# Will this change to a Trainium2 kernel pass its check?

The kernel runs 3 model parts in a row (beit, dsv2, gptneo) on the 8 cores of one Trainium2 chip. It is written with Tile and Bass and kept as a source tree under src/, which a build step joins into one file. The check builds it, runs it in the instruction-level simulator with the race detector on, and compares the outputs with a reference. The source before the change passes.

## The change

~~~diff
--- a/src/beit/attention.py
+++ b/src/beit/attention.py
@@ -6,23 +6,25 @@
 def run(env, t):
     nc, sb = env.nc, env.sb
     here, start, pT = slice(t * 128, (t + 1) * 128), 384 - 128 * t, sb[f"beit.pT{t % 2}"]
-    turned = env.ps.take(TURN, (HEADS, TT, 128), BF)
+    lanes = [slice(h * DH, (h + 1) * DH) for h in range(HEADS)]
+    ps, inverse = [sb[f"beit.p{(2 * t + h) % 4}"] for h in range(HEADS)], []
     for h in range(HEADS):
-        lanes = slice(h * DH, (h + 1) * DH)
         s = env.ps.take(WIDE, (T,))
         accumulate(nc, s[:], [
             (env.k["flip"], sb["beit.bias"][:, h, start : start + T]),
-            (sb["beit.qT"][lanes, here], sb["beit.kT"][lanes, :]),
+            (sb["beit.qT"][lanes[h], here], sb["beit.kT"][lanes[h], :]),
         ])
-        p = sb[f"beit.p{(2 * t + h) % 4}"]
-        softmax.rows(env, p[:], s[:])
+        inverse.append(softmax.weights(env, ps[h][:], s[:]))
+    yield
+    turned = env.ps.take(TURN, (HEADS, TT, 128), BF)
+    for h in range(HEADS):
         for r in range(TT):
-            nc.tensor.transpose(turned[:, h, r, :], p[:, r * 128 : (r + 1) * 128], env.k["eye"])
+            nc.tensor.transpose(turned[:, h, r, :], ps[h][:, r * 128 : (r + 1) * 128], env.k["eye"])
         nc.scalar.copy(pT[:, h], turned[:, h])
+    yield
     mix = env.ps.take(SMALL, (128,))
     for h in range(HEADS):
-        lanes = slice(h * DH, (h + 1) * DH)
-        accumulate(nc, mix[lanes, :], [(sb["beit.v"][:, r, lanes], pT[:, h, r, :]) for r in range(TT)])
-    nc.vector.tensor_scalar(sb["beit.mixT"][:, t, :], mix[:], env.vec("beit.b_v"), None, ALU.add)
-    env.ex.swap(sb["beit.mix_all"][:, t], sb["beit.mixT"][:, t, :], "R p (S c) -> S p R c")
+        accumulate(nc, mix[:, lanes[h]], [(pT[:, h, r, :], sb["beit.v"][:, r, lanes[h]]) for r in range(TT)])
+        nc.vector.tensor_scalar(sb["beit.mix"][:, t, lanes[h]], mix[:, lanes[h]], inverse[h], None, ALU.mult)
+    env.ex.swap(sb["beit.mix_all"][:, t], sb["beit.mix"][:, t], "R (S t) c -> S (R t) c")
 
--- a/src/beit/config.py
+++ b/src/beit/config.py
@@ -9,13 +9,13 @@
 ORDER = (1, 2, 3, 0)
 SPEC = {
     "beit_w_q": (None, WAY8), "beit_w_k": (None, WAY8), "beit_w_v": (None, WAY8),
-    "beit_b_q": (WAY8,), "beit_b_k": (WAY8,), "beit_b_v": (WAY8,), "beit_pos_bias": (WAY8, None),
+    "beit_b_q": (WAY8,), "beit_b_k": (WAY8,), "beit_pos_bias": (WAY8, None),
     "beit_w_up": (None, WAY8), "beit_b_up": (WAY8,), "beit_w_down": (WAY8, None),
 }
 VECTORS = [
     *((n, f"beit_{n}", KT) for n in ("g_a", "b_a")),
-    *((n, f"beit_{n}", 1) for n in ("b_q", "b_k", "b_v")),
-    *((n, f"beit_{n}", KT) for n in ("b_o", "ls_a", "g_m", "b_m", "b_down", "ls_m")),
+    *((n, f"beit_{n}", 1) for n in ("b_q", "b_k")),
+    *((n, f"beit_{n}", KT) for n in ("b_v", "b_o", "ls_a", "g_m", "b_m", "b_down", "ls_m")),
     ("b_up", "beit_b_up", MT),
 ]
 
--- a/src/beit/ffn.py
+++ b/src/beit/ffn.py
@@ -2,6 +2,10 @@
 from src.common.banks import WIDE
 from src.common.matmul import accumulate
 from src.common.types import ACT
+def run(env, t):
+    up(env, t)
+    yield
+    down(env, t)
 def up(env, t):
     nc, sb, hid = env.nc, env.sb, env.sb[f"beit.hid{t % 2}"]
     acts = sb["beit.h2T_all"][:, t]
--- a/src/beit/finish.py
+++ b/src/beit/finish.py
@@ -8,6 +8,7 @@
     y = env.small.tile([128, KT, SHARE], F32, name="y")
     nc.vector.tensor_tensor(y[:], ps[:], env.vec.spread("beit.ls_m", SHARE), ALU.mult)
     nc.vector.tensor_tensor(sb["beit.yT"][:, t], y[:], sb["beit.base_m"][:, t], ALU.add)
+    yield
 def output(env):
     nc, sb = env.nc, env.sb
     flat, rows = sb["beit.y_flat"], sb["beit.y_rows"]
--- a/src/beit/plan.py
+++ b/src/beit/plan.py
@@ -17,7 +17,7 @@
     Buf("beit.bias", (HEADS, SPAN), BF, "start", "beit.attention"),
     *(Buf(f"beit.p{i}", (T,), BF, "beit.attention", "beit.attention") for i in range(4)),
     *(Buf(f"beit.pT{i}", (HEADS, TT, 128), BF, "beit.attention", "beit.attention") for i in range(2)),
-    Buf("beit.mixT", (TT, 128), BF, "beit.attention", "beit.attention"),
+    Buf("beit.mix", (TT, 128), BF, "beit.attention", "beit.attention"),
     Buf("beit.w_o", (8, D), BF, "start", "beit.ffn"),
     Buf("beit.x2T", (TT, KT, SHARE), F32, "beit.attention", "beit.ffn"),
     Buf("beit.base_m", (TT, KT, SHARE), F32, "beit.attention", "beit.ffn"),
@@ -29,7 +29,7 @@
     Buf("beit.yT", (TT, KT, SHARE), BF, "beit.ffn", "beit.output"),
     Buf("beit.y_flat", (KT, OWN), BF, "beit.output", "beit.output"),
     Buf("beit.y_rows", (D,), BF, "beit.output", "beit.output", OWN),
-    Buf("beit.mix_all", (TT, 8, SHARE), BF, "beit.qkv", "beit.ffn"),
+    Buf("beit.mix_all", (TT, 128), BF, "beit.qkv", "beit.ffn"),
     Buf("beit.h2T_all", (TT, 8, KT, SHARE), BF, "beit.qkv", "beit.ffn"),
     Buf("beit.parts", (TT, D), BF, "beit.qkv", "beit.ffn"),
 ]
--- a/src/beit/project.py
+++ b/src/beit/project.py
@@ -2,21 +2,27 @@
 from src.common import norms
 from src.common.banks import SMALL
 from src.common.matmul import accumulate
-from src.common.types import ALU, BF, SHARE
+from src.common.types import ALU, BF, F32, SHARE
 def run(env, t):
     nc, sb = env.nc, env.sb
     x2, own = sb["beit.x2T"][:, t], slice(t * SHARE, (t + 1) * SHARE)
     spread = lambda name: env.vec.spread(f"beit.{name}", SHARE)
+    turned = env.ps.take(SMALL, (8, SHARE), BF)
+    nc.tensor.transpose(turned[:], sb["beit.mix_all"][:, t], env.k["eye"])
+    mix = env.small.tile([128, 8, SHARE], BF, name="mixT")
+    nc.vector.tensor_tensor(mix[:], turned[:], spread("b_v"), ALU.add)
+    yield
     ps = env.ps.take(SMALL, (KT, SHARE))
     for m in range(KT):
-        accumulate(nc, ps[:, m, :], [(sb["beit.w_o"][:, r, m * 128 : (m + 1) * 128], sb["beit.mix_all"][:, t, r, :]) for r in range(8)])
+        accumulate(nc, ps[:, m, :], [(sb["beit.w_o"][:, r, m * 128 : (m + 1) * 128], mix[:, r, :]) for r in range(8)])
     nc.vector.tensor_tensor(x2, ps[:], spread("ls_a"), ALU.mult)
     nc.vector.tensor_tensor(x2, x2, sb["beit.base_a"][:, :, own], ALU.add)
     rounded = env.small.tile([128, KT, SHARE], BF, name="rounded")
     nc.scalar.copy(rounded[:], x2)
-    norms.columns_layer_norm(env, sb["beit.h2T"][:, t], x2, rounded[:], D, EPS, spread("g_m"), spread("b_m"))
+    yield
+    yield from norms.columns_layer_norm(env, sb["beit.h2T"][:, t], x2, rounded[:], D, EPS, spread("g_m"), spread("b_m"))
     env.ex.gather(sb["beit.h2T_all"][:, t], sb["beit.h2T"][:, t], "R p j t -> S p R j t")
-    base = sb["beit.base_m"][:, t]
-    nc.gpsimd.tensor_tensor(base, spread("b_down"), spread("ls_m"), ALU.mult)
-    nc.gpsimd.tensor_tensor(base, base, x2, ALU.add)
+    both = env.small.tile([128, KT], F32, name="bias_scale")
+    nc.vector.tensor_tensor(both[:], env.vec("beit.b_down"), env.vec("beit.ls_m"), ALU.mult)
+    nc.vector.tensor_tensor(sb["beit.base_m"][:, t], x2, both[:].unsqueeze(2).to_broadcast([128, KT, SHARE]), ALU.add)
 
--- a/src/common/norms.py
+++ b/src/common/norms.py
@@ -21,23 +21,23 @@
     _, blocks, n = x.shape
     ps = env.ps.take(SMALL, (n,))
     accumulate(env.nc, ps[:], [(env.k["ones"], x[:, j, :]) for j in range(blocks)])
-    return ps
+    return ps[:]
 def squares(env, x):
     sq = env.small.tile([128, *x.shape[1:]], BF, name="squares")
     env.nc.scalar.activation(sq[:], x, ACT.Square)
     return sq[:]
 def load_tables(env):
     env.nc.scalar.preload_act_table_set("natural_log_exp_and_others")
-def columns_rms(env, x, count, eps):
-    return rsqrt(env, column_sums(env, squares(env, x))[:], x.shape[2:], 1.0 / count, eps)
 def columns_layer_norm(env, out, x, bf, count, eps, gain, bias):
     nc, (_, blocks, n) = env.nc, x.shape
     over = lambda t: t[:].unsqueeze(1).to_broadcast([128, blocks, n])
     mean = env.small.tile([128, n], F32, name="mean")
-    nc.vector.tensor_scalar(mean[:], column_sums(env, bf)[:], 1.0 / count, None, ALU.mult)
+    nc.vector.tensor_scalar(mean[:], column_sums(env, bf), 1.0 / count, None, ALU.mult)
     c = env.small.tile([128, blocks, n], F32, name="centered")
     nc.vector.tensor_tensor(c[:], x, over(mean), ALU.subtract)
-    rstd = columns_rms(env, c[:], count, eps)
+    sq = squares(env, c[:])
+    yield
+    rstd = rsqrt(env, column_sums(env, sq), (n,), 1.0 / count, eps)
     nc.vector.tensor_tensor(c[:], c[:], over(rstd), ALU.mult)
     nc.vector.tensor_tensor(c[:], c[:], gain, ALU.mult)
     nc.vector.tensor_tensor(out, c[:], bias, ALU.add)
--- /dev/null
+++ b/src/common/order.py
@@ -0,0 +1,19 @@
+def run(*threads):
+    for thread in threads:
+        for _ in thread:
+            pass
+def pipeline(threads, lag=1):
+    active, threads, step = [], list(threads), 0
+    while active or threads:
+        if threads and step % lag == 0:
+            active.insert(0, threads.pop(0))
+        active = [t for t in active if next(t, active) is not active]
+        step += 1
+def weave(*threads):
+    active = list(threads)
+    while active:
+        active = [t for t in active if next(t, active) is not active]
+def chain(*threads):
+    for thread in threads:
+        yield from thread
+
--- a/src/common/softmax.py
+++ b/src/common/softmax.py
@@ -1,5 +1,5 @@
 from src.common.types import ACT, ALU, AX, F32
-def rows(env, out, s, scale=1.0):
+def weights(env, out, s, scale=1.0):
     nc, n = env.nc, s.shape[0]
     top = env.small.tile([128, 1], F32, name="top")
     nc.vector.tensor_reduce(top[:n], s, axis=AX.X, op=ALU.max, negate=True)
@@ -11,5 +11,8 @@
     nc.scalar.activation(out, s, ACT.Exp, bias=top[:n], scale=scale, accum_out=total[:n])
     inverse = env.small.tile([128, 1], F32, name="inverse")
     nc.vector.reciprocal(inverse[:n], total[:n])
-    nc.vector.tensor_scalar(out, out, inverse[:n], None, ALU.mult)
+    return inverse[:n]
+def rows(env, out, s, scale=1.0):
+    inverse = weights(env, out, s, scale)
+    env.nc.vector.tensor_scalar(out, out, inverse, None, ALU.mult)
 
--- a/src/dsv2/attention.py
+++ b/src/dsv2/attention.py
@@ -6,18 +6,21 @@
 def run(env, a):
     nc, sb, pT = env.nc, env.sb, env.sb[f"dsv2.pT{a % 2}"]
     here, n = slice(a * 128, (a + 1) * 128), (a + 1) * 128
-    turned = env.ps.take(TURN, (HEADS, TT, 128), BF)
+    ps = [sb[f"dsv2.p{h}"] for h in range(HEADS)]
     for h in range(HEADS):
         lanes = slice(h * ROPE, (h + 1) * ROPE)
         s = env.ps.take(WIDE, (T,))
         nc.tensor.matmul(s[:, :n], lhsT=sb["dsv2.qT"][:, h, here], rhs=sb["dsv2.kT"][:, h, :n], start=True, stop=False)
         nc.tensor.matmul(s[:, :n], lhsT=sb["dsv2.q_rotT"][lanes, here], rhs=sb["dsv2.k_rotT"][lanes, :n], start=False, stop=False)
         nc.tensor.matmul(s[:, here], lhsT=env.k["eye"], rhs=env.k["mask"], start=False, stop=True)
-        p = sb[f"dsv2.p{h}"]
-        softmax.rows(env, p[:, :n], s[:, :n], SCALE)
+        softmax.rows(env, ps[h][:, :n], s[:, :n], SCALE)
+    yield
+    turned = env.ps.take(TURN, (HEADS, TT, 128), BF)
+    for h in range(HEADS):
         for r in range(a + 1):
-            nc.tensor.transpose(turned[:, h, r, :], p[:, r * 128 : (r + 1) * 128], env.k["eye"])
+            nc.tensor.transpose(turned[:, h, r, :], ps[h][:, r * 128 : (r + 1) * 128], env.k["eye"])
         env.evac.copy(pT[:, h, : a + 1], turned[:, h, : a + 1])
+    yield
     mix = env.ps.take(SMALL, (HEADS, 128))
     for h in range(HEADS):
         accumulate(nc, mix[:, h, :], [(sb["dsv2.v"][:, r, h * 128 : (h + 1) * 128], pT[:, h, r, :]) for r in range(a + 1)])
--- a/src/dsv2/experts.py
+++ b/src/dsv2/experts.py
@@ -17,6 +17,7 @@
             weight = sb["dsv2.gate" if cols.stop <= EXPERT else "dsv2.gate_mixed"]
             nc.vector.tensor_tensor(silu[:n], silu[:n], weight[:n, here], ALU.mult)
         nc.vector.tensor_tensor(sb[f"dsv2.hid{a % 2}"][:n, m, :], ps[:n, 1, :], silu[:n], ALU.mult)
+        yield
 def down(env, a):
     nc, sb = env.nc, env.sb
     part, hid, w = sb[f"dsv2.part{a % 2}"], sb[f"dsv2.hid{a % 2}"], sb["dsv2.w_down"]
@@ -24,6 +25,7 @@
         ps = env.ps.take(WIDE, (512,))
         accumulate(nc, ps[:], [(hid[:n, m, :], w[:n, m, c : c + 512]) for m, n in enumerate(SIZES)])
         env.evac.copy(part[:, c : c + 512], ps[:])
+        yield
     if a == TT - 1:
         env.ex.gather(sb["neo.x_parts"][:], part[128 - SHARE :, :], "R t n -> S (R t) n")
     env.ex.swap(sb["dsv2.parts"][:, a], part[:], "R (S t) n -> S (R t) n")
--- a/src/dsv2/finish.py
+++ b/src/dsv2/finish.py
@@ -7,6 +7,7 @@
     ps = reduce.columns(env, sb["dsv2.parts"][:, a], KT)
     nc.vector.tensor_tensor(y, ps[:], sb["dsv2.x2T"][:, a], ALU.add)
     rows = sb["dsv2.y_rows"]
+    yield
     for c in range(0, KT, 8):
         turned = env.ps.take(TURN, (1024,), BF, SHARE)
         for j in range(8):
--- a/src/dsv2/hand.py
+++ b/src/dsv2/hand.py
@@ -1,5 +1,5 @@
 from src.common import norms
-from src.common.banks import SMALL
+from src.common.banks import SMALL, TURN
 from src.common.matmul import accumulate
 from src.common.types import ALU, BF, F32, SHARE
 from src.dsv2.config import EPS, HALF, KH, KL, LORA, ROPE
@@ -14,17 +14,21 @@
     for half in (0, 1):
         gain = env.vec("dsv2.g_a")[:, half * KH : (half + 1) * KH].unsqueeze(2).to_broadcast([128, KH, SHARE])
         nc.vector.tensor_tensor(h[:, half], y, gain, ALU.mult)
-    ps = env.ps.take(SMALL, (KL + 1, SHARE))
+    squares = norms.squares(env, y)
+    yield
+    ps = env.ps.take(TURN, (KL + 1, SHARE))
     product = lambda out, cols: accumulate(nc, out, [(w[:, half, j, cols], h[:, half, j, :]) for half in (0, 1) for j in range(KH)])
     for m in range(KL):
         product(ps[:, m, :], slice(m * 128, (m + 1) * 128))
     product(ps[:ROPE, KEY, :], slice(LORA, LORA + ROPE))
     v = env.small.tile([128, 2, SHARE], F32, name="both_v")
-    nc.vector.tensor_scalar(v[:, 0], norms.column_sums(env, norms.squares(env, y))[:], 1.0 / HALF, EPS, ALU.mult, ALU.add)
+    nc.vector.tensor_scalar(v[:, 0], norms.column_sums(env, squares), 1.0 / HALF, EPS, ALU.mult, ALU.add)
+    squares = norms.squares(env, ps[:, :KL])
     key = env.small.tile([128, SHARE], BF, name="key")
     nc.vector.tensor_copy(key[:ROPE], ps[:ROPE, KEY, :])
+    yield
     mean = env.small.tile([128, SHARE], F32, name="mean_lat")
-    nc.vector.tensor_scalar(mean[:], norms.column_sums(env, norms.squares(env, ps[:, :KL]))[:], 1.0 / LORA, None, ALU.mult)
+    nc.vector.tensor_scalar(mean[:], norms.column_sums(env, squares), 1.0 / LORA, None, ALU.mult)
     nc.vector.scalar_tensor_tensor(v[:, 1], v[:, 0], EPS, mean[:], ALU.mult, ALU.add)
     r = norms.rsqrt(env, v[:], (2, SHARE))
     lat = env.small.tile([128, KL, SHARE], F32, name="lat")
--- a/src/dsv2/lift.py
+++ b/src/dsv2/lift.py
@@ -8,6 +8,7 @@
     w = sb["dsv2.w_lift"][:].rearrange("p j (h c) -> p j h c", h=HEADS)
     nc.vector.tensor_copy(flat[:].rearrange("p j (r t) -> p r j t", r=8), lat[:, :, :KL, :])
     nc.scalar.copy(sb["dsv2.k_rotT"][:, here].rearrange("p (r t) -> p r t", r=8), lat[:, :, KEY, :])
+    yield
     ps = env.ps.take(WIDE, (HEADS, 128))
     for h in range(HEADS):
         accumulate(nc, ps[:, h, :], [(w[:, j, h, :DV], flat[:, j, :]) for j in range(KL)])
--- a/src/dsv2/project.py
+++ b/src/dsv2/project.py
@@ -4,6 +4,7 @@
 from src.common.types import ALU, BF, F32, SHARE
 from src.dsv2.config import D, EPS, HEADS, KH, KT, TT
 def run(env, a):
+    yield
     nc, sb, part = env.nc, env.sb, env.sb[f"dsv2.part{a % 2}"]
     for c in range(0, D, 512):
         ps = env.ps.take(WIDE, (512,))
@@ -17,7 +18,9 @@
     halves = lambda ap: ap.rearrange("p (h j) t -> p h j t", h=2)
     y = sb["beit.yT"][:, a + 1].unsqueeze(1).to_broadcast([128, 2, KH, SHARE])
     nc.vector.tensor_tensor(halves(x2), halves(ps[:]), y, ALU.add)
-    r = norms.columns_rms(env, x2, D, EPS)
+    squares = norms.squares(env, x2)
+    yield
+    r = norms.rsqrt(env, norms.column_sums(env, squares), (SHARE,), 1.0 / D, EPS)
     nc.vector.tensor_tensor(h[:], x2, r[:].unsqueeze(1).to_broadcast([128, KT, SHARE]), ALU.mult)
     nc.vector.tensor_tensor(sb["dsv2.h2T"][:, a], h[:], env.vec.spread("dsv2.g_m", SHARE), ALU.mult)
     env.ex.gather(sb["dsv2.h2T_all"][:, a], sb["dsv2.h2T"][:, a], "R p j t -> S p R j t")
--- a/src/dsv2/query.py
+++ b/src/dsv2/query.py
@@ -12,6 +12,7 @@
     parts = sb["dsv2.latT"][:, a]
     nc.vector.tensor_tensor(norm[:].rearrange("p (r t) -> p r t", r=8), parts[:, :, NORM, :], parts[:, :, NORM + 1, :], ALU.add)
     nc.vector.tensor_tensor(raw[:], ps[:, HEADS, :], norm[:], ALU.mult)
+    yield
     turned = env.ps.take(SMALL, (128,))
     nc.tensor.matmul(turned[:], lhsT=env.k["turn"], rhs=raw[:], start=True, stop=True)
     nc.vector.tensor_tensor(sb["dsv2.qT"][:, :, here], ps[:, :HEADS, :], norm[:].unsqueeze(1).to_broadcast([128, HEADS, 128]), ALU.mult)
--- a/src/gptneo/attention.py
+++ b/src/gptneo/attention.py
@@ -11,17 +11,20 @@
         nc.tensor.matmul(sT[:, i : i + 1], lhsT=sb["neo.kT"][:, h, b, :], rhs=q[:, i : i + 1], start=True, stop=True)
     nc.vector.tensor_tensor(sb["neo.qk"][:], q[:], kv[:, 0, :], ALU.mult)
     nc.vector.tensor_copy(sb["neo.s"][:], sT[:])
+    yield
     s = env.ps.take(SMALL, (PAST + 1,), rows=PAIRS)
     nc.tensor.transpose(s[:, :PAST], sb["neo.s"][:], env.k.eye32)
     nc.tensor.matmul(s[:, PAST:], lhsT=sb["neo.qk"][:], rhs=env.k.ones32, start=True, stop=True)
     p = sb["neo.p"]
     softmax.rows(env, p[:], s[:], SCALE)
     nc.vector.tensor_scalar(sb["neo.p_new"][:], env.k["eye"][:PAIRS, :PAIRS], p[:, PAST:], None, ALU.mult)
+    yield
     pT = env.ps.take(SMALL, (2, PAIRS))
     nc.tensor.transpose(pT[:, 0, :], p[:, :PAST], env.k.eye32[:PAIRS, :PAIRS])
     nc.tensor.matmul(pT[:, 1, :], lhsT=env.k["ones"][:PAIRS, :], rhs=sb["neo.p_new"][:], start=True, stop=True)
     nc.vector.tensor_copy(sb["neo.pT"][:], pT[:, 0, :])
     nc.vector.tensor_tensor(sb["neo.new"][:], pT[:, 1, :], kv[:, 1, :], ALU.mult)
+    yield
     mix = env.ps.take(SMALL, (PAIRS,))
     for h, b, i in pairs:
         nc.tensor.matmul(mix[:, i : i + 1], lhsT=sb["neo.v_past"][:, b, h, :], rhs=sb["neo.pT"][:, i : i + 1], start=True, stop=True)
--- a/src/gptneo/finish.py
+++ b/src/gptneo/finish.py
@@ -9,9 +9,11 @@
         turned = env.ps.take(TURN, (1024,), BF, B)
         for j in range(8):
             nc.tensor.transpose(turned[:, j * 128 : (j + 1) * 128], sb["neo.xT"][:, c + j, :], env.k["eye"])
+        yield
         nc.vector.tensor_tensor(sb["neo.base"][:, cols], turned[:], sb["neo.b_o"][:, cols], ALU.add)
 def run(env):
     nc, sb = env.nc, env.sb
+    yield
     for c in range(0, D, 512):
         cols = slice(c, c + 512)
         ps = env.ps.take(WIDE, (512,), rows=B)
--- a/src/gptneo/norm.py
+++ b/src/gptneo/norm.py
@@ -6,5 +6,6 @@
     env.vec.turn("neo")
     ps = reduce.columns(env, sb["neo.x_parts"], KT)
     nc.vector.tensor_tensor(x[:], ps[:], sb["neo.res"][:, 7], ALU.add)
-    norms.columns_layer_norm(env, sb["neo.hT"][:], x[:], x[:], D, EPS, env.vec.spread("neo.g_a", B), env.vec.spread("neo.b_a", B))
+    yield
+    yield from norms.columns_layer_norm(env, sb["neo.hT"][:], x[:], x[:], D, EPS, env.vec.spread("neo.g_a", B), env.vec.spread("neo.b_a", B))
 
--- a/src/gptneo/plan.py
+++ b/src/gptneo/plan.py
@@ -9,7 +9,7 @@
     Buf("neo.kT", (HEADS, B, PAST), BF, "neo.cache", "neo.attention"),
     *(Buf(f"neo.w_{n}", (KT, HEADS * DH), BF, "dsv2.experts", "neo.attention") for n in "qkv"),
     Buf("neo.v_past", (B, HEADS, DH), BF, "dsv2.experts", "neo.attention"),
-    Buf("neo.w_o", (HEADS, D), BF, "dsv2.experts", "neo.attention"),
+    Buf("neo.w_o", (HEADS, D), BF, "neo.attention", "neo.attention"),
     Buf("neo.b_o", (D,), BF, "dsv2.experts", "end", B),
     Buf("neo.xT", (KT, B), BF, "dsv2.experts", "neo.attention"),
     Buf("neo.hT", (KT, B), BF, "dsv2.experts", "neo.attention"),
--- a/src/gptneo/project.py
+++ b/src/gptneo/project.py
@@ -6,6 +6,7 @@
     for c in range(0, D, 512):
         ps = env.ps.take(WIDE, (512,), rows=B)
         accumulate(nc, ps[:], [(sb["neo.mixT"][:, h * B : (h + 1) * B], sb["neo.w_o"][:, h, c : c + 512]) for h in range(HEADS)])
+        yield
         env.evac.copy(part[:, c : c + 512], ps[:])
     env.ex.gather(sb["neo.parts"][:], part[:], "R t n -> S (R t) n")
 
--- a/src/gptneo/qkv.py
+++ b/src/gptneo/qkv.py
@@ -8,6 +8,7 @@
         for h in range(HEADS):
             cols = slice(h * 128, (h + 1) * 128)
             accumulate(nc, ps[:, i, h * B : (h + 1) * B], [(sb[f"neo.w_{n}"][:, j, cols], sb["neo.hT"][:, j, :]) for j in range(KT)])
+        yield
     nc.vector.tensor_copy(sb["neo.q"][:], ps[:, 0, :])
     nc.scalar.copy(sb["neo.kv"][:], ps[:, 1:, :])
 
--- a/src/schedule.py
+++ b/src/schedule.py
@@ -5,8 +5,11 @@
 from src.beit import plan as beit_plan
 from src.beit import project as beit_project
 from src.beit import qkv as beit_qkv
+from src.beit.config import ORDER
 from src.common import norms
-from src.common.types import BF
+from src.common.order import chain, pipeline, weave
+from src.common.order import run as run_all
+from src.common.types import BF, ENG
 from src.dsv2 import attention as dsv2_attention
 from src.dsv2 import experts as dsv2_experts
 from src.dsv2 import finish as dsv2_finish
@@ -37,53 +40,46 @@
     env.phase("beit.qkv")
     with env.ex.open("beit", [env.sb[n] for n in (*beit_plan.LANDING, *dsv2_plan.HANDED)], 18):
         beit_qkv.run(env)
-        env.tc.no_sync_barrier()
         env.phase("beit.attention")
-        A, P, U, D, F = beit_attention.run, beit_project.run, beit_ffn.up, beit_ffn.down, beit_finish.run
-        steps = [(A, 1), (A, 2), (P, 1), (A, 3), (P, 2), (A, 0), (P, 3)]
-        for stage, t in steps:
-            stage(env, t)
-        env.tc.no_sync_barrier()
+        pipeline([beit_attention.run(env, t) for t in ORDER])
+        pipeline([beit_project.run(env, t) for t in ORDER], lag=2)
         env.phase("dsv2.fold")
         env.vec.turn("dsv2")
         dsv2_fold.tables(env)
         dsv2_fold.run(env)
         env.phase("beit.ffn")
-        H = lambda env, t: dsv2_hand.run(env, t - 1)
-        steps = [(U, 1), (D, 1), (P, 0), (U, 2), (D, 2), (U, 3), (F, 1), (H, 1), (D, 3), (U, 0), (F, 2), (H, 2), (D, 0), (F, 3), (H, 3), (F, 0)]
-        for stage, t in steps:
-            stage(env, t)
+        U = lambda t: beit_ffn.run(env, t)
+        H = lambda t: chain(beit_finish.run(env, t), dsv2_hand.run(env, t - 1))
+        run_all(U(1), U(2), U(3))
+        weave(H(1), U(0))
+        pipeline([H(2), H(3), beit_finish.run(env, 0)], lag=3)
 def second_half(env):
     env.phase("dsv2.attention")
     env.landing["beit_rows"] = env.nc.dram_tensor("beit_rows", [8, 64, 1024], BF)
     env.landing["dsv2_rows"] = env.nc.dram_tensor("dsv2_rows", [3, 8, 16, 2048], BF)
     landing = [*(env.sb[n] for n in (*dsv2_plan.LANDING, *neo_plan.LANDING)), *env.landing.values()]
     with env.ex.open("dsv2", landing, 16):
-        Q, L, A, P, N = dsv2_query.run, dsv2_lift.run, dsv2_attention.run, dsv2_project.run, dsv2_project.norm
-        steps = [(Q, 0), (L, 0), (A, 0), (P, 0), (Q, 1), (L, 1), (A, 1), (P, 1), (N, 0), (Q, 2), (L, 2), (A, 2), (P, 2), (N, 1), (N, 2)]
-        for stage, a in steps:
-            stage(env, a)
+        block = lambda a: chain(*(stage(env, a) for stage in (dsv2_query.run, dsv2_lift.run, dsv2_attention.run, dsv2_project.run)))
+        N = lambda a: dsv2_project.norm(env, a)
+        run_all(block(0))
+        weave(block(1), chain(block(2)))
+        run_all(N(0), N(1), N(2))
         env.phase("beit.output")
         beit_finish.output(env)
         env.phase("neo.cache")
         neo_cache.run(env)
         env.phase("dsv2.experts")
-        U, D, F = dsv2_experts.up, dsv2_experts.down, dsv2_finish.run
-        U(env, 0), D(env, 0), U(env, 2), D(env, 2)
-        F(env, 0)
-        U(env, 1, range(0, 4))
-        neo_norm.run(env)
-        U(env, 1, range(4, 7))
+        U = lambda a, *columns: dsv2_experts.up(env, a, *columns)
+        D, F = (lambda a: dsv2_experts.down(env, a)), (lambda a: dsv2_finish.run(env, a))
+        run_all(U(0), D(0), U(2), D(2))
+        weave(F(0), U(1, range(0, 4)))
+        run_all(neo_norm.run(env))
+        run_all(U(1, range(4, 7)))
         env.phase("neo.attention")
-        neo_qkv.run(env)
-        F(env, 2)
-        neo_attention.run(env)
-        neo_project.run(env)
-        D(env, 1)
-        neo_finish.base(env)
-        neo_finish.run(env)
-        F(env, 1)
+        run_all(neo_qkv.run(env), F(2), neo_attention.run(env), neo_project.run(env), D(1))
+        run_all(neo_finish.base(env), neo_finish.run(env), F(1))
 def run(env):
-    first_half(env)
-    second_half(env)
+    with env.tc.manual_schedule(engines={ENG.PE}):
+        first_half(env)
+        second_half(env)
 
~~~

## Review

The diff holds sb["dsv2.p{h}"] over a yield in src/dsv2/attention.py while src/schedule.py weaves block(1) with block(2). Which buffers named dsv2 exist over src/, and which carry an index?

~~~text
$ grep -rnE 'dsv2\.(p\{|pT|p[0-9]|flat|norm|raw|lat|k_rotT|q_rotT|qT|kT|v"|part\{|mix)|Buf\(f?"dsv2' src
src/dsv2/experts.py:22:    part, hid, w = sb[f"dsv2.part{a % 2}"], sb[f"dsv2.hid{a % 2}"], sb["dsv2.w_down"]
src/dsv2/query.py:12:    parts = sb["dsv2.latT"][:, a]
src/dsv2/query.py:17:    nc.vector.tensor_tensor(sb["dsv2.qT"][:, :, here], ps[:, :HEADS, :], norm[:].unsqueeze(1).to_broadcast([128, HEADS, 128]), ALU.mult)
src/dsv2/query.py:20:    nc.vector.tensor_tensor(sb["dsv2.q_rotT"][:, here], sb["dsv2.q_sin"][:], raw[:], ALU.add)
src/dsv2/hand.py:10:    y, out = sb["beit.yT"][:, a + 1], sb["dsv2.latT_own"][:, a]
src/dsv2/hand.py:36:    env.ex.gather(sb["dsv2.latT"][:, a], out, "R p j t -> S p R j t")
src/dsv2/project.py:7:    nc, sb, part = env.nc, env.sb, env.sb[f"dsv2.part{a % 2}"]
src/dsv2/project.py:10:        accumulate(nc, ps[:], [(sb["dsv2.mixT"][:, a, h, :], sb["dsv2.w_o"][:, h, c : c + 512]) for h in range(HEADS)])
src/dsv2/plan.py:9:    Buf("dsv2.w_q", (2, KH, QW), BF, "start", "dsv2.fold"),
src/dsv2/plan.py:10:    Buf("dsv2.w_kv", (2, KH, KVW), BF, "start", "beit.ffn"),
src/dsv2/plan.py:11:    Buf("dsv2.wf_q", (KH, QW), BF, "dsv2.fold", "dsv2.attention"),
src/dsv2/plan.py:12:    *(Buf(f"dsv2.{n}", (TT, 32), BF, "start", "dsv2.fold") for n in ("cos", "sin")),
src/dsv2/plan.py:13:    *(Buf(f"dsv2.{n}_own", (32,), BF, "start", "dsv2.fold", OWN) for n in ("cos", "sin")),
src/dsv2/plan.py:14:    Buf("dsv2.wide", (TT, 128), BF, "dsv2.fold", "dsv2.fold"),
src/dsv2/plan.py:15:    *(Buf(f"dsv2.{n}T", (T,), BF, "dsv2.fold", "dsv2.attention") for n in ("cos", "sin")),
src/dsv2/plan.py:16:    *(Buf(f"dsv2.{n}_ownT", (OWN,), BF, "dsv2.fold", "beit.ffn") for n in ("cos", "sin")),
src/dsv2/plan.py:17:    Buf("dsv2.latT_own", (TT, BLOCKS, SHARE), BF, "beit.ffn", "dsv2.attention"),
src/dsv2/plan.py:18:    Buf("dsv2.qT", (HEADS, T), BF, "dsv2.attention", "dsv2.attention"),
src/dsv2/plan.py:19:    Buf("dsv2.q_raw", (128,), BF, "dsv2.attention", "dsv2.attention"),
src/dsv2/plan.py:20:    Buf("dsv2.q_norm", (128,), F32, "dsv2.attention", "dsv2.attention"),
src/dsv2/plan.py:21:    Buf("dsv2.q_sin", (128,), F32, "dsv2.attention", "dsv2.attention"),
src/dsv2/plan.py:22:    Buf("dsv2.q_rotT", (T,), BF, "dsv2.attention", "dsv2.attention"),
src/dsv2/plan.py:23:    Buf("dsv2.w_lift", (KL, LIFTW), BF, "start", "dsv2.attention"),
src/dsv2/plan.py:24:    Buf("dsv2.lat_flat", (KL, 128), BF, "dsv2.attention", "dsv2.attention"),
src/dsv2/plan.py:25:    Buf("dsv2.kT", (HEADS, T), BF, "dsv2.attention", "dsv2.attention"),
src/dsv2/plan.py:26:    Buf("dsv2.k_rotT", (T,), BF, "dsv2.attention", "dsv2.attention"),
src/dsv2/plan.py:27:    Buf("dsv2.v", (TT, 256), BF, "dsv2.attention", "dsv2.attention"),
src/dsv2/plan.py:28:    *(Buf(f"dsv2.p{i}", (T,), BF, "dsv2.attention", "dsv2.attention") for i in range(2)),
src/dsv2/plan.py:29:    *(Buf(f"dsv2.pT{i}", (HEADS, TT, 128), BF, "dsv2.attention", "dsv2.attention") for i in range(2)),
src/dsv2/plan.py:30:    Buf("dsv2.mixT", (TT, HEADS, 128), BF, "dsv2.attention", "dsv2.attention"),
src/dsv2/plan.py:31:    Buf("dsv2.w_o", (2, D), BF, "start", "dsv2.attention"),
src/dsv2/plan.py:32:    *(Buf(f"dsv2.part{i}", (D,), BF, "dsv2.attention", "neo.attention") for i in range(2)),
src/dsv2/plan.py:33:    Buf("dsv2.x2T", (TT, KT, SHARE), F32, "dsv2.attention", "end"),
src/dsv2/plan.py:34:    Buf("dsv2.h2T", (TT, KT, SHARE), BF, "dsv2.attention", "dsv2.experts"),
src/dsv2/plan.py:35:    Buf("dsv2.gate", (T,), BF, "start", "dsv2.experts"),
src/dsv2/plan.py:36:    Buf("dsv2.gate_mixed", (T,), BF, "start", "dsv2.experts"),
src/dsv2/plan.py:37:    Buf("dsv2.w_gate", (KT, HID), BF, "beit.attention", "dsv2.experts"),
src/dsv2/plan.py:38:    Buf("dsv2.w_up", (KT, HID), BF, "beit.ffn", "dsv2.experts"),
src/dsv2/plan.py:39:    *(Buf(f"dsv2.silu{i}", (128,), BF, "dsv2.experts", "neo.attention") for i in range(3)),
src/dsv2/plan.py:40:    *(Buf(f"dsv2.hid{i}", (MT, 128), BF, "dsv2.experts", "neo.attention") for i in range(2)),
(59 lines in all)
~~~

src/dsv2/plan.py 19, 20, 21, 24 and 28 list single q_raw, q_norm, q_sin and lat_flat and p0, p1 without a block index. The diff puts one yield into src/dsv2/query.py. Which of these tiles are written before that yield and read after it?

~~~text
$ cat -n src/dsv2/query.py | sed -n '1,25p'
1	from src.common.banks import SMALL, WIDE
2	from src.common.matmul import accumulate
3	from src.common.types import ALU
4	from src.dsv2.config import HEADS, KH
5	from src.dsv2.hand import NORM
6	def run(env, a):
7	    nc, sb, w = env.nc, env.sb, env.sb["dsv2.wf_q"]
8	    here, acts, raw, norm = slice(a * 128, (a + 1) * 128), sb["dsv2.hT"][:, a], sb["dsv2.q_raw"], sb["dsv2.q_norm"]
9	    ps = env.ps.take(WIDE, (HEADS + 1, 128))
10	    for m in (HEADS, 0, 1):
11	        accumulate(nc, ps[:, m, :], [(w[:, j, m * 128 : (m + 1) * 128], acts[:, :, j, :]) for j in range(KH)])
12	    parts = sb["dsv2.latT"][:, a]
13	    nc.vector.tensor_tensor(norm[:].rearrange("p (r t) -> p r t", r=8), parts[:, :, NORM, :], parts[:, :, NORM + 1, :], ALU.add)
14	    nc.vector.tensor_tensor(raw[:], ps[:, HEADS, :], norm[:], ALU.mult)
15	    turned = env.ps.take(SMALL, (128,))
16	    nc.tensor.matmul(turned[:], lhsT=env.k["turn"], rhs=raw[:], start=True, stop=True)
17	    nc.vector.tensor_tensor(sb["dsv2.qT"][:, :, here], ps[:, :HEADS, :], norm[:].unsqueeze(1).to_broadcast([128, HEADS, 128]), ALU.mult)
18	    nc.vector.tensor_tensor(raw[:], raw[:], sb["dsv2.cosT"][:, here], ALU.mult)
19	    nc.vector.tensor_tensor(sb["dsv2.q_sin"][:], turned[:], sb["dsv2.sinT"][:, here], ALU.mult)
20	    nc.vector.tensor_tensor(sb["dsv2.q_rotT"][:, here], sb["dsv2.q_sin"][:], raw[:], ALU.add)
~~~

By query.py 13-14 q_norm and q_raw are written before the hunk's yield, and lines 16-20 read them after it. Where do src files make env.small, env.ps and env.sb, with which slot counts?

~~~text
$ grep -rnE 'bufs|tile_pool|def take|def open|def swap|def gather|class |barrier|manual_schedule|SMALL *=|SMALL,|WIDE *=|TURN *=|priority|dsv2_experts\.|\.small *=' src
src/main.py:20:    bufs = [*consts.BUFS, *beit_plan.BUFS, *dsv2_plan.BUFS, *neo_plan.BUFS]
src/main.py:23:        env.sb = Arena(stack.enter_context(tc.sbuf_pool(name="arena", bufs=1)), bufs, schedule.PHASES)
src/main.py:24:        env.small = stack.enter_context(tc.sbuf_pool(name="small", bufs=2))
src/main.py:25:        env.ps = Banks(stack.enter_context(tc.psum_pool(name="banks", bufs=1)))
src/gptneo/plan.py:7:    *vectors.bufs("neo", VECTORS, "dsv2.experts"),
src/gptneo/attention.py:9:    sT = env.ps.take(SMALL, (PAIRS,))
src/gptneo/attention.py:14:    s = env.ps.take(SMALL, (PAST + 1,), rows=PAIRS)
src/gptneo/attention.py:20:    pT = env.ps.take(SMALL, (2, PAIRS))
src/gptneo/attention.py:25:    mix = env.ps.take(SMALL, (PAIRS,))
src/gptneo/qkv.py:6:    ps = env.ps.take(SMALL, (3, PAIRS))
src/schedule.py:40:        env.tc.no_sync_barrier()
src/schedule.py:46:        env.tc.no_sync_barrier()
src/schedule.py:71:        U, D, F = dsv2_experts.up, dsv2_experts.down, dsv2_finish.run
src/common/reduce.py:4:    ps = env.ps.take(SMALL, (blocks, SHARE))
src/common/arena.py:4:class Buf(NamedTuple):
src/common/arena.py:17:def place(bufs, stages):
src/common/arena.py:19:    spans = {b.name: (at[b.first], at[b.last]) for b in bufs}
src/common/arena.py:20:    assert len(spans) == len(bufs), "two buffers of one name"
src/common/arena.py:22:    for b in sorted(bufs, key=lambda b: (-b.bytes, b.name)):
src/common/arena.py:33:    return offsets, max(offsets[b.name] + b.bytes for b in bufs)
src/common/arena.py:34:class Arena:
src/common/arena.py:35:    def __init__(self, pool, bufs, stages):
src/common/arena.py:36:        self.pool, self.bufs, self.made = pool, {b.name: b for b in bufs}, {}
src/common/arena.py:37:        self.offsets, self.used = place(bufs, stages)
src/common/arena.py:40:        b = self.bufs[name]
src/common/banks.py:3:WIDE = (0, 1, 2)
src/common/banks.py:4:TURN = (3, 4)
src/common/banks.py:5:SMALL = (5, 6, 7)
src/common/banks.py:6:class Banks:
src/common/banks.py:9:    def take(self, ring, shape, dtype=F32, rows=P):
src/common/stream.py:3:class Load(NamedTuple):
src/common/stream.py:7:class Stream:
src/common/stream.py:12:            self.waiting.setdefault(env.sb.bufs[load.buf].first, []).append(load)
src/common/evac.py:2:class Evac:
src/common/consts.py:6:class Consts:
src/common/vectors.py:5:def bufs(layer, columns, last):
src/common/vectors.py:14:class Vectors:
src/common/env.py:2:class Env:
src/common/env.py:5:        self.sb = self.ps = self.ex = self.k = self.vec = self.small = self.evac = self.stream = None
src/common/exchange.py:2:class Exchange:
(59 lines in all)
~~~

src/main.py line 24 gives env.small bufs=2; Banks rings are in src/common/banks.py. The diff keeps inverse tiles of softmax.weights alive over yields, up to six before a read. Where does the library declare a pool's tile and release?

~~~text
$ grep -rnE 'def tile\(|def sbuf_pool|def psum_pool|release|__del__|def manual_schedule|stale|rotat|alloc_tile|class .*Pool' lib/concourse
(library or docs, not printed)
~~~

The grep did not show the slot rule; it pointed to lib/concourse/tile_rust.pyi lines 77-174, where class TilePool declares tile and release. From env.small bufs=2 and the inverse list of the diff: which arguments does tile take?

~~~text
$ cat -n lib/concourse/tile_rust.pyi | sed -n '98,176p'
(library or docs, not printed)
~~~

Those stub lines show that tile takes tag, bufs and offset, but not the slot rule, so the inverse hazard stays open. Do the pages in docs print a rule for slots?

~~~text
$ grep -rnE '[Ss]lot|manual_schedule|released|deadlock|bufs=' docs
(library or docs, not printed)
~~~

The docs lines printed no rule for slots, so the inverse hazard stays open. The src/dsv2/lift.py hunk adds a yield after two copies. What does run write before that yield and read after it?

~~~text
$ cat -n src/dsv2/lift.py | sed -n '1,25p'
1	from src.common.banks import WIDE
2	from src.common.matmul import accumulate
3	from src.dsv2.config import DV, HEADS, KL
4	from src.dsv2.hand import KEY
5	def run(env, a):
6	    nc, sb, flat = env.nc, env.sb, env.sb["dsv2.lat_flat"]
7	    here, lat = slice(a * 128, (a + 1) * 128), sb["dsv2.latT"][:, a]
8	    w = sb["dsv2.w_lift"][:].rearrange("p j (h c) -> p j h c", h=HEADS)
9	    nc.vector.tensor_copy(flat[:].rearrange("p j (r t) -> p r j t", r=8), lat[:, :, :KL, :])
10	    nc.scalar.copy(sb["dsv2.k_rotT"][:, here].rearrange("p (r t) -> p r t", r=8), lat[:, :, KEY, :])
11	    ps = env.ps.take(WIDE, (HEADS, 128))
12	    for h in range(HEADS):
13	        accumulate(nc, ps[:, h, :], [(w[:, j, h, :DV], flat[:, j, :]) for j in range(KL)])
14	    env.evac.copy(sb["dsv2.kT"][:, :, here], ps[:])
15	    ps = env.ps.take(WIDE, (HEADS * DV,))
16	    accumulate(nc, ps[:], [(flat[:, j, :], w[:, j, :, DV:]) for j in range(KL)])
17	    env.evac.copy(sb["dsv2.v"][:, a, :], ps[:])
~~~

lift.py 9 writes the single lat_flat before the hunk's yield; 13 and 16 read it after, so block(2) can replace block(1)'s copy. From the grep hit src/common/arena.py 34-40: does Arena hand both blocks one tile of that name, and when may bytes be shared?

~~~text
$ cat -n src/common/arena.py | sed -n '1,60p'
1	from typing import NamedTuple
2	from src.common.types import F32, P
3	ALIGN = 64
4	class Buf(NamedTuple):
5	    name: str
6	    shape: tuple
7	    dtype: object
8	    first: str
9	    last: str
10	    rows: int = P
11	    @property
12	    def bytes(self):
13	        n = 4 if self.dtype == F32 else 2
14	        for s in self.shape:
15	            n *= s
16	        return -(-n // ALIGN) * ALIGN
17	def place(bufs, stages):
18	    at = {name: i for i, name in enumerate(stages)}
19	    spans = {b.name: (at[b.first], at[b.last]) for b in bufs}
20	    assert len(spans) == len(bufs), "two buffers of one name"
21	    offsets, done = {}, []
22	    for b in sorted(bufs, key=lambda b: (-b.bytes, b.name)):
23	        lo, hi = spans[b.name]
24	        assert lo <= hi, b.name
25	        taken = sorted((offsets[o.name], offsets[o.name] + o.bytes) for o in done if spans[o.name][0] <= hi and lo <= spans[o.name][1])
26	        spot = 0
27	        for start, end in taken:
28	            if spot + b.bytes <= start:
29	                break
30	            spot = max(spot, end)
31	        offsets[b.name] = spot
32	        done.append(b)
33	    return offsets, max(offsets[b.name] + b.bytes for b in bufs)
34	class Arena:
35	    def __init__(self, pool, bufs, stages):
36	        self.pool, self.bufs, self.made = pool, {b.name: b for b in bufs}, {}
37	        self.offsets, self.used = place(bufs, stages)
38	        self.at, self.now = {name: i for i, name in enumerate(stages)}, 0
39	    def __getitem__(self, name):
40	        b = self.bufs[name]
41	        assert self.at[b.first] <= self.now <= self.at[b.last], f"{name} used outside {b.first}..{b.last}"
42	        if name not in self.made:
43	            label = name.replace(".", "_")
44	            self.made[name] = self.pool.tile([b.rows, *b.shape], b.dtype, name=label, tag=label, offset=self.offsets[name])
45	        return self.made[name]
~~~

The arena.py listing, lines 39-45, shows for lat_flat: one tile per name. The hunks also hold PSUM from env.ps.take over yields, in the rings of src/common/banks.py 3-9. Does take make a new tile for each bank, and how does the ring turn?

~~~text
$ cat -n src/common/banks.py | sed -n '1,30p'
1	from src.common.types import F32, P
2	BANK = 2048
3	WIDE = (0, 1, 2)
4	TURN = (3, 4)
5	SMALL = (5, 6, 7)
6	class Banks:
7	    def __init__(self, pool):
8	        self.pool, self.count, self.turn = pool, 0, {}
9	    def take(self, ring, shape, dtype=F32, rows=P):
10	        i = self.turn.get(ring, 0)
11	        self.turn[ring] = (i + 1) % len(ring)
12	        self.count += 1
13	        label = f"bank{ring[i]}_{self.count}"
14	        return self.pool.tile([rows, *shape], dtype, name=label, tag=label, offset=ring[i] * BANK)
~~~

Arena lines 42-45 give one tile per name, so both blocks share lat_flat; two names can share bytes only when their phase spans do not meet. Banks lines 10-14 make a new tile per take on a turning ring. The schedule hunk drops barriers: who increments and waits in src/common/exchange.py?

~~~text
$ cat -n src/common/exchange.py | sed -n '1,70p'
1	from src.common.types import ALL
2	class Exchange:
3	    def __init__(self, tc):
4	        self.tc, self.handle, self.next = tc, None, 0
5	    def open(self, name, landing, count):
6	        return Opened(self, name, [t[:] for t in landing], count)
7	    def _send(self, dst, src, **pattern):
8	        sem = self.handle.sems[self.next]
9	        self.next += 1
10	        with self.tc.high_priority():
11	            inc = self.handle.remote_dma_broadcast_einops(dst, src, remote_sem=sem, **pattern)
12	        return self.handle.wait_inc(sem, inc, acquire=[dst])
13	    def gather(self, dst, src, pattern):
14	        return self._send(dst, src, repeat=pattern)
15	    def swap(self, dst, src, pattern):
16	        return self._send(dst, src, rearrange=pattern)
17	class Opened:
18	    def __init__(self, exchange, name, landing, count):
19	        self.exchange = exchange
20	        self.context = exchange.tc.collective(replica_groups=ALL, shared_outs=landing, sems=count, stream=name)
21	    def __enter__(self):
22	        self.exchange.handle, self.exchange.next = self.context.__enter__(), 0
23	    def __exit__(self, *error):
24	        self.exchange.handle = None
25	        return self.context.__exit__(*error)
~~~

exchange.py 7-12 gives every send its own semaphore by self.next and passes it to wait_inc with the increment returned, so no count is shared within a collective. The norms and plan hunks remain: who still uses columns_rms or mixT?

~~~text
$ grep -rnE 'columns_rms|column_sums|columns_layer_norm|softmax\.|b_v|beit\.mix|neo\.w_o|PHASES|waiting|def phase|def add|neo_norm|q_raw|q_norm|q_sin|lat_flat' src
src/main.py:23:        env.sb = Arena(stack.enter_context(tc.sbuf_pool(name="arena", bufs=1)), bufs, schedule.PHASES)
src/gptneo/norm.py:9:    norms.columns_layer_norm(env, sb["neo.hT"][:], x[:], x[:], D, EPS, env.vec.spread("neo.g_a", B), env.vec.spread("neo.b_a", B))
src/gptneo/project.py:8:        accumulate(nc, ps[:], [(sb["neo.mixT"][:, h * B : (h + 1) * B], sb["neo.w_o"][:, h, c : c + 512]) for h in range(HEADS)])
src/gptneo/plan.py:12:    Buf("neo.w_o", (HEADS, D), BF, "dsv2.experts", "neo.attention"),
src/gptneo/plan.py:42:    out.append(Load("neo.w_o", whole, blocks(ins["gptneo_w_o"][:, :])))
src/gptneo/attention.py:18:    softmax.rows(env, p[:], s[:], SCALE)
src/schedule.py:22:from src.gptneo import norm as neo_norm
src/schedule.py:26:PHASES = [
src/schedule.py:75:        neo_norm.run(env)
src/common/stream.py:9:        self.env, self.waiting, self.turn = env, {}, 0
src/common/stream.py:12:            self.waiting.setdefault(env.sb.bufs[load.buf].first, []).append(load)
src/common/stream.py:14:        loads = self.waiting.pop(stage, ())
src/common/env.py:7:    def phase(self, name):
src/common/norms.py:20:def column_sums(env, x):
src/common/norms.py:31:def columns_rms(env, x, count, eps):
src/common/norms.py:32:    return rsqrt(env, column_sums(env, squares(env, x))[:], x.shape[2:], 1.0 / count, eps)
src/common/norms.py:33:def columns_layer_norm(env, out, x, bf, count, eps, gain, bias):
src/common/norms.py:37:    nc.vector.tensor_scalar(mean[:], column_sums(env, bf)[:], 1.0 / count, None, ALU.mult)
src/common/norms.py:40:    rstd = columns_rms(env, c[:], count, eps)
src/beit/config.py:12:    "beit_b_q": (WAY8,), "beit_b_k": (WAY8,), "beit_b_v": (WAY8,), "beit_pos_bias": (WAY8, None),
src/beit/config.py:17:    *((n, f"beit_{n}", 1) for n in ("b_q", "b_k", "b_v")),
src/beit/project.py:12:        accumulate(nc, ps[:, m, :], [(sb["beit.w_o"][:, r, m * 128 : (m + 1) * 128], sb["beit.mix_all"][:, t, r, :]) for r in range(8)])
src/beit/project.py:17:    norms.columns_layer_norm(env, sb["beit.h2T"][:, t], x2, rounded[:], D, EPS, spread("g_m"), spread("b_m"))
src/beit/plan.py:20:    Buf("beit.mixT", (TT, 128), BF, "beit.attention", "beit.attention"),
src/beit/plan.py:32:    Buf("beit.mix_all", (TT, 8, SHARE), BF, "beit.qkv", "beit.ffn"),
src/beit/plan.py:36:LANDING = ("beit.mix_all", "beit.h2T_all", "beit.parts")
src/beit/attention.py:18:        softmax.rows(env, p[:], s[:])
src/beit/attention.py:26:    nc.vector.tensor_scalar(sb["beit.mixT"][:, t, :], mix[:], env.vec("beit.b_v"), None, ALU.add)
src/beit/attention.py:27:    env.ex.swap(sb["beit.mix_all"][:, t], sb["beit.mixT"][:, t, :], "R p (S c) -> S p R c")
src/dsv2/query.py:8:    here, acts, raw, norm = slice(a * 128, (a + 1) * 128), sb["dsv2.hT"][:, a], sb["dsv2.q_raw"], sb["dsv2.q_norm"]
src/dsv2/query.py:19:    nc.vector.tensor_tensor(sb["dsv2.q_sin"][:], turned[:], sb["dsv2.sinT"][:, here], ALU.mult)
src/dsv2/query.py:20:    nc.vector.tensor_tensor(sb["dsv2.q_rotT"][:, here], sb["dsv2.q_sin"][:], raw[:], ALU.add)
src/dsv2/hand.py:23:    nc.vector.tensor_scalar(v[:, 0], norms.column_sums(env, norms.squares(env, y))[:], 1.0 / HALF, EPS, ALU.mult, ALU.add)
src/dsv2/hand.py:27:    nc.vector.tensor_scalar(mean[:], norms.column_sums(env, norms.squares(env, ps[:, :KL]))[:], 1.0 / LORA, None, ALU.mult)
src/dsv2/project.py:20:    r = norms.columns_rms(env, x2, D, EPS)
src/dsv2/plan.py:19:    Buf("dsv2.q_raw", (128,), BF, "dsv2.attention", "dsv2.attention"),
src/dsv2/plan.py:20:    Buf("dsv2.q_norm", (128,), F32, "dsv2.attention", "dsv2.attention"),
src/dsv2/plan.py:21:    Buf("dsv2.q_sin", (128,), F32, "dsv2.attention", "dsv2.attention"),
src/dsv2/plan.py:24:    Buf("dsv2.lat_flat", (KL, 128), BF, "dsv2.attention", "dsv2.attention"),
src/dsv2/lift.py:6:    nc, sb, flat = env.nc, env.sb, env.sb["dsv2.lat_flat"]
(41 lines in all)
~~~

No line of src/ outside the hunks uses beit.mixT or the one-line columns_rms; query.py, lift.py and plan.py alone name q_raw, q_norm and lat_flat. The shared-tile weave weighs most: does docs/SKILL.md say that Tile orders accesses by program order, or refuses an overwrite before a read?

~~~text
$ grep -rnE 'program order|overwritten before|never read|unread write|write-after-read|WAR' docs/SKILL.md
(nothing)
~~~

The grep in docs/SKILL.md printed nothing, so the point of tracking stays open. Query.py, lift.py, plan.py and arena.py lines show that both woven blocks overwrite one another's tiles.

## Verdict

1. The change turns the stages into generators and weaves block(1) with block(2), both starting in the same round; the chain around block(2) holds nothing else. Before, steps ran Q, L, A, P of block 1 whole before Q of block 2.
2. dsv2/plan.py 19, 20, 24, 28 give q_raw, q_norm, lat_flat, p0 and p1 no block index; arena.py 42-45 returns one tile per name.
3. Round 1: block 1 writes q_norm and q_raw (query.py 13-14) and yields; block 2 writes both. Round 2: block 1 reads block 2's values in lines 16-20, and line 18 scales q_raw in place before block 2 reads it.
4. Round 2 also writes lat_flat (lift.py 9) for block 1, then block 2. Round 3 builds block 1's kT and v from block 2's latents (13-17).
5. Round 3 writes p0 and p1 for both; round 4 transposes block 2's weights for block 1. One round of lag would separate each pair.
6. Exchange: exchange.py 7-12 gives each send its own semaphore, which closes shared counts; the effect of the dropped barriers is open.
7. Open: slot waits on the inverse tiles with bufs=2 (main.py 24), PE's manual order, neo.w_o placement and Tile's tracking, which likely follows the issue order. Query banks look safe: two WIDE takes on a ring of three (banks.py 3) before the reads.
8. Likely result: finite but wrong outputs.

Forecast: wrong values.

## The check

~~~text
tile_stack_beit_dsv2_gptneo.py: 42 modules, 1149 lines
Relative error of output 0 in the simulator: 3.434e-03
Relative error of output 1 in the simulator: 2.782e-01
Relative error of output 2 in the simulator: 2.595e-01
E   AssertionError: relative error 2.782095e-01 > 2e-2 in output 1
E   assert 0.2782094652672317 < 0.02
1 failed
~~~

## Finding the cause

The run failed with relative errors 2.782e-01 and 2.595e-01 in outputs 1 and 2 and passed output 0, as the weave of the two blocks would bring about. Does norm in src/dsv2/project.py hold exactly one yield, so that N(0) ahead of block(2) delays it by one round?

~~~text
$ cat -n src/dsv2/project.py | sed -n '1,30p'
1	from src.common import norms, reduce
2	from src.common.banks import WIDE
3	from src.common.matmul import accumulate
4	from src.common.types import ALU, BF, F32, SHARE
5	from src.dsv2.config import D, EPS, HEADS, KH, KT, TT
6	def run(env, a):
7	    yield
8	    nc, sb, part = env.nc, env.sb, env.sb[f"dsv2.part{a % 2}"]
9	    for c in range(0, D, 512):
10	        ps = env.ps.take(WIDE, (512,))
11	        accumulate(nc, ps[:], [(sb["dsv2.mixT"][:, a, h, :], sb["dsv2.w_o"][:, h, c : c + 512]) for h in range(HEADS)])
12	        env.evac.copy(part[:, c : c + 512], ps[:])
13	    env.ex.swap(sb["dsv2.parts"][:, a], part[:], "R (S t) n -> S (R t) n")
14	def norm(env, a):
15	    nc, sb = env.nc, env.sb
16	    x2, h = sb["dsv2.x2T"][:, a], env.small.tile([128, KT, SHARE], F32, name="centered")
17	    ps = reduce.columns(env, sb["dsv2.parts"][:, a], KT)
18	    halves = lambda ap: ap.rearrange("p (h j) t -> p h j t", h=2)
19	    y = sb["beit.yT"][:, a + 1].unsqueeze(1).to_broadcast([128, 2, KH, SHARE])
20	    nc.vector.tensor_tensor(halves(x2), halves(ps[:]), y, ALU.add)
21	    squares = norms.squares(env, x2)
22	    yield
23	    r = norms.rsqrt(env, norms.column_sums(env, squares), (SHARE,), 1.0 / D, EPS)
24	    nc.vector.tensor_tensor(h[:], x2, r[:].unsqueeze(1).to_broadcast([128, KT, SHARE]), ALU.mult)
25	    nc.vector.tensor_tensor(sb["dsv2.h2T"][:, a], h[:], env.vec.spread("dsv2.g_m", SHARE), ALU.mult)
26	    env.ex.gather(sb["dsv2.h2T_all"][:, a], sb["dsv2.h2T"][:, a], "R p j t -> S p R j t")
27	    if a == TT - 1:
28	        rounded = env.small.tile([128, KT, SHARE], BF, name="rounded2")
29	        nc.scalar.copy(rounded[:], x2)
30	        env.ex.gather(sb["neo.res"][:], rounded[:], "R p j t -> S p R j t")
~~~

The listing of src/dsv2/project.py shows one yield in norm, at line 22. The remaining rounds depend on the other stages: which yields stand in src/dsv2 and in src/common/order.py, and at which lines does src/schedule.py weave the blocks?

~~~text
$ grep -rnE 'yield|weave\(|run_all\(N|block = ' src
src/gptneo/norm.py:9:    yield
src/gptneo/norm.py:10:    yield from norms.columns_layer_norm(env, sb["neo.hT"][:], x[:], x[:], D, EPS, env.vec.spread("neo.g_a", B), env.vec.spread("neo.b_a", B))
src/gptneo/project.py:9:        yield
src/gptneo/finish.py:12:        yield
src/gptneo/finish.py:16:    yield
src/gptneo/attention.py:14:    yield
src/gptneo/attention.py:21:    yield
src/gptneo/attention.py:27:    yield
src/gptneo/qkv.py:11:        yield
src/schedule.py:54:        weave(H(1), U(0))
src/schedule.py:62:        block = lambda a: chain(*(stage(env, a) for stage in (dsv2_query.run, dsv2_lift.run, dsv2_attention.run, dsv2_project.run)))
src/schedule.py:65:        weave(block(1), chain(block(2)))
src/schedule.py:66:        run_all(N(0), N(1), N(2))
src/schedule.py:75:        weave(F(0), U(1, range(0, 4)))
src/common/order.py:12:def weave(*threads):
src/common/order.py:18:        yield from thread
src/common/norms.py:39:    yield
src/beit/project.py:14:    yield
src/beit/project.py:22:    yield
src/beit/project.py:23:    yield from norms.columns_layer_norm(env, sb["beit.h2T"][:, t], x2, rounded[:], D, EPS, spread("g_m"), spread("b_m"))
src/beit/finish.py:11:    yield
src/beit/attention.py:18:    yield
src/beit/attention.py:24:    yield
src/beit/ffn.py:7:    yield
src/dsv2/experts.py:20:        yield
src/dsv2/experts.py:28:        yield
src/dsv2/query.py:15:    yield
src/dsv2/hand.py:18:    yield
src/dsv2/hand.py:29:    yield
src/dsv2/project.py:7:    yield
src/dsv2/project.py:22:    yield
src/dsv2/lift.py:11:    yield
src/dsv2/finish.py:10:    yield
src/dsv2/attention.py:17:    yield
src/dsv2/attention.py:23:    yield
~~~

Project.py line 22 is the one yield in norm, so N(0) ahead of block(2) delays query.py by one round.

The assertion names output 1, relative error 2.782e-01; output 2 stands at 2.595e-01 and output 0 is right. src/schedule.py line 65 starts block(1) and block(2) in the same round. Three of the block's four stages yield while unindexed tiles still have to be read: query.py 15 after q_norm and q_raw, lift.py 11 after lat_flat, attention.py 17 after p0 and p1. arena.py 42-45 returns one tile per name. In each of those rounds block 1 writes first, block 2 writes over it, and block 1 reads block 2's values in the next round, so queries, keys, values and weights of block 1 are wrong. N(0) holds one yield (project.py 22) but runs after the weave, at line 66, where it gives no lag.

~~~diff
--- a/src/schedule.py
+++ b/src/schedule.py
@@ -62,8 +62,8 @@
         block = lambda a: chain(*(stage(env, a) for stage in (dsv2_query.run, dsv2_lift.run, dsv2_attention.run, dsv2_project.run)))
         N = lambda a: dsv2_project.norm(env, a)
         run_all(block(0))
-        weave(block(1), chain(block(2)))
-        run_all(N(0), N(1), N(2))
+        weave(block(1), chain(N(0), block(2)))
+        run_all(N(1), N(2))
         env.phase("beit.output")
         beit_finish.output(env)
         env.phase("neo.cache")
~~~

Block 2 starts one round after block 1 and weave advances block 1 first, so each shared tile is read before block 2 writes it. The check likely passes, with outputs 1 and 2 at a relative error below 2e-2; output 0 likely stays at 3.434e-03.

~~~text
tile_stack_beit_dsv2_gptneo.py: 42 modules, 1149 lines
Relative error of output 0 in the simulator: 3.434e-03
Relative error of output 1 in the simulator: 5.876e-03
Relative error of output 2 in the simulator: 6.491e-03
1 passed
~~~

## Why

In src/schedule.py, weave(block(1), chain(block(2))) starts both blocks in one round. Three of a block's four stages yield between writing and reading tiles without a block index: q_norm and q_raw in src/dsv2/query.py, lat_flat in src/dsv2/lift.py, p0 and p1 in src/dsv2/attention.py. Arena in src/common/arena.py returns one tile per name, so block 2's writes fall between block 1's writes and reads. Output 1 had a relative error of 2.782e-01; with N(0), which yields once, ahead of block(2), the check passed, output 1 at 5.876e-03. The runs do not isolate each tile's share.

In these runs, outputs 1 and 2 met the limit where block 1's reads of those tiles preceded block 2's writes to them in program order, and missed it where those writes came between block 1's writes and reads.

Read before the verdict: src/dsv2/query.py:1-25, lib/concourse/tile_rust.pyi:98-176, src/dsv2/lift.py:1-25, src/common/arena.py:1-60, src/common/banks.py:1-30, src/common/exchange.py:1-70.
